# Will this change to a Trainium2 kernel pass its check?

The kernel runs 3 model parts in a row (gptneo, yuan, nllbd) on the 8 cores of one Trainium2 chip. It is written with Tile and Bass and kept as a source tree under src/, which a build step joins into one file. The check builds it, runs it in the instruction-level simulator with the race detector on, and compares the outputs with a reference. The source before the change passes.

## The change

~~~diff
--- a/src/common/kernel.py
+++ b/src/common/kernel.py
@@ -15,11 +15,14 @@
         self.lanes = [self.pe, self.act, self.dve, self.pool, self.sp]
         self.section, self.done = 0, None
         self.stream = Stream(self)
+        self.tables = {"exp": "natural_log_exp_and_others", "gelu": "gelu_apprx_tanh_and_others"}
     def lists(self, point, *tensors):
         self.done.setdefault((point.sem, point.value), []).extend(t[:] for t in tensors)
     def ends(self, point, *names):
         self.named.update(names)
         self.lists(point, *(self.arena.peek(n) for n in names))
+    def table(self, which):
+        self.nc.scalar.preload_act_table_set(self.tables[which])
     @contextmanager
     def stage(self, name):
         self.section += 1
--- a/src/common/stream.py
+++ b/src/common/stream.py
@@ -4,13 +4,12 @@
     def __init__(self, k):
         self.k = k
         self.sems = [k.tc.alloc_semaphore(f"load{i}") for i in range(RING)]
-        self.small_sems = {"act": k.tc.alloc_semaphore("small_act"), "pool": k.tc.alloc_semaphore("small_pool")}
+        self.groups = {}
         self.turn = 0
         self.restart()
     def restart(self):
         self.counts = [0] * RING
-        self.small_counts = {"act": 0, "pool": 0}
-    def load(self, name, source, part=None, after=()):
+    def load(self, name, source, part=None, after=(), run=None):
         k, slot = self.k, self.turn % RING
         self.turn += 1
         sem = self.sems[slot]
@@ -18,19 +17,18 @@
             k.sp.wait(Point(sem, self.counts[slot], k.section))
         k.sp.wait(*after)
         tensor = k.arena.peek(name)
-        k.nc.sync.dma_start(out=part(tensor) if part else tensor[:], in_=source).then_inc(sem, 16)
+        k.nc.sync.dma_start(out=part(tensor) if part else tensor[:], in_=source, max_dma_last_dim=run).then_inc(sem, 16)
         self.counts[slot] += 16
         point = Point(sem, self.counts[slot], k.section)
         k.lists(point, tensor)
         return point
-    def small(self, queue, *loads):
-        k, tensors, sem = self.k, {}, self.small_sems[queue]
-        engine = k.nc.scalar if queue == "act" else k.nc.gpsimd
+    def group(self, label, engine, loads):
+        k, tensors = self.k, {}
+        sem = self.groups[label] = k.tc.alloc_semaphore(label)
         for name, part, source in loads:
             t = tensors.setdefault(name, k.arena.peek(name))
             engine.dma_start(out=part(t), in_=source).then_inc(sem, 16)
-            self.small_counts[queue] += 16
-        point = Point(sem, self.small_counts[queue], k.section)
+        point = Point(sem, 16 * len(loads), k.section)
         k.lists(point, *tensors.values())
         return point
 
--- a/src/common/vectors.py
+++ b/src/common/vectors.py
@@ -18,13 +18,13 @@
             out.append((f"bias_rows{int(late)}", rows(at - EARLY_BIASES * late, n), k.ins[v].rearrange("(m p) -> m p", p=128)))
     return out
 def load_early(k):
-    return k.stream.small("act", *_loads(k, EARLY))
+    return k.stream.group("early", k.nc.scalar, _loads(k, EARLY))
 def load_late(k):
     ins, part = k.ins, lambda a, n: lambda t: t[:, a:a + n]
     loads = _loads(k, [v for v in (*GAINS, *BIASES) if v not in EARLY])
     loads += [("turn_row", part(0, 64), ins["yuan_cos"][:, :]), ("turn_row", part(64, 64), ins["yuan_sin"][:, :])]
     loads += [(t, part(0, n), ins[v].rearrange("(a n) -> a n", a=1)) for t, n, v in (("g_bd", 256, "gptneo_b_down"), ("n_bd", 128, "nllbd_b_down"))]
-    return k.stream.small("pool", *loads)
+    return k.stream.group("late", k.nc.gpsimd, loads)
 def spread_early(k, landed, ident, bank):
     nc, pe, dve = k.nc, k.pe, k.dve
     pe.wait(landed, ident)
--- /dev/null
+++ b/src/common/warm.py
@@ -0,0 +1,5 @@
+def run(k, bank, n):
+    for _ in range(n):
+        k.nc.tensor.matmul(out=k.bank(bank), lhsT=k.sb("zeros")[:, 0:128], rhs=k.sb("zeros")[:], start=True, stop=True, skip_group_check=True)
+    k.pe.mark(k.nc.tensor.matmul(out=k.bank(bank), lhsT=k.sb("zeros")[:, 0:128], rhs=k.sb("zeros")[:], start=True, stop=True, skip_group_check=True))
+
--- a/src/nllbd/cross.py
+++ b/src/nllbd/cross.py
@@ -2,9 +2,10 @@
 from src.nllbd import mixing
 from src.nllbd.config import CQ_BANK, CROSS_BANKS, CROSS_MIX, CROSS_TURN, MEM_TILES, TILES
 from src.nllbd.self_in import query
-def run(k, tiles):
+def run(k, tiles, landed):
     nc, pe, h = k.nc, k.pe, k.sb("n_h")
     out = k.bank(CQ_BANK)[:, 0:128]
+    pe.wait(landed)
     for t in range(TILES):
         pe.wait(tiles[t])
         m = nc.tensor.matmul(out=out, lhsT=k.sb("n_wcq")[:, t, :], rhs=h[:, t, :], start=t == 0, stop=t == TILES - 1)
--- a/src/nllbd/loads.py
+++ b/src/nllbd/loads.py
@@ -3,18 +3,28 @@
     out = {"nllbd_w_" + n: cols for n in ("q", "k", "v", "cq", "ck", "cv", "up")}
     out.update({"nllbd_b_" + n: vec for n in ("q", "k", "v", "cq", "ck", "cv", "up", "down")})
     return {**out, "nllbd_w_down": rows}
-def weights(k, after):
-    ins, load = k.ins, k.stream.load
-    tiled = lambda n: ins["nllbd_w_" + n].rearrange("(p k) n -> p k n", k=TILES)
-    line = lambda n: ins["nllbd_b_" + n].rearrange("(a n) -> a n", a=1)
-    load("n_mem", ins["nllbd_mem"].rearrange("(a p) n -> p a n", a=MEM_TILES), after=after)
-    for n in ("ck", "cv", "q", "k", "v"):
-        load("n_w" + n, tiled(n))
-    load("n_bo", line("o"))
-    load("n_wo", ins["nllbd_w_o"].rearrange("(k p) n -> p k n", p=128))
-    load("n_wcq", tiled("cq"))
-    load("n_bco", line("co"))
-    load("n_wco", ins["nllbd_w_co"].rearrange("(k p) n -> p k n", p=128))
-    load("n_up", tiled("up"))
-    load("n_down", ins["nllbd_w_down"].rearrange("(m p) n -> p m n", m=HIDDEN))
+def _tiled(k, names, after=()):
+    return [k.stream.load("n_w" + n, k.ins["nllbd_w_" + n].rearrange("(p k) n -> p k n", k=TILES), after=after) for n in names]
+def _line(k, name, v):
+    return k.stream.load(name, k.ins["nllbd_b_" + v].rearrange("(a n) -> a n", a=1))
+def _whole(k, name, v, n):
+    w = k.ins["nllbd_" + v].rearrange("(k p) n -> p k n", p=128)
+    return [k.stream.load(name, w[:, t, :], lambda x: x[:, t, :]) for t in range(n)]
+def memory(k, after):
+    k.sp.wait(*after)
+    _whole(k, "n_mem", "mem", MEM_TILES)
+def self_weights(k, after):
+    qkv = _tiled(k, ("q", "k", "v"), after)
+    line = _line(k, "n_bo", "o")
+    _tiled(k, ("ck", "cv"))
+    _whole(k, "n_wo", "w_o", TILES)
+    return qkv, line
+def cross_weights(k, after):
+    q, = _tiled(k, ("cq",), after)
+    line = _line(k, "n_bco", "co")
+    _whole(k, "n_wco", "w_co", TILES)
+    return q, line
+def mlp_weights(k, after):
+    up = k.stream.load("n_up", k.ins["nllbd_w_up"].rearrange("(p k) n -> p k n", k=TILES), after=after)
+    return up, _whole(k, "n_down", "w_down", HIDDEN)
 
--- a/src/nllbd/memory.py
+++ b/src/nllbd/memory.py
@@ -13,17 +13,16 @@
     for n in ("n_ck", "n_cv", "n_kp", "n_vp"):
         p = k.pool.mark(k.nc.gpsimd.memset(k.sb(n)[:], 0.0))
     return p
-def projected(k, ready, cleared):
+def projected(k):
     nc, memt = k.nc, k.sb("n_memt")
-    k.pe.wait(*ready)
     out = k.bank(CK_BANK)[:, 0:384]
     for t in range(TILES):
         m = nc.tensor.matmul(out=out, lhsT=k.sb("n_wck")[:, t, :], rhs=memt[:, t, :], start=t == 0, stop=t == TILES - 1)
     p = k.pe.mark(m)
     ck, b = k.sb("n_ck"), bias(k, "nllbd_b_ck")
-    k.dve.wait(p, cleared)
+    k.dve.wait(p)
     k.dve.mark(nc.vector.tensor_scalar(out=ck[0:64, 0, :], in0=out[0:64], scalar1=b[0:64], scalar2=None, op0=OP.add))
-    k.act.wait(p, cleared)
+    k.act.wait(p)
     k.act.mark(nc.scalar.activation(out=ck[64:128, 1, :], in_=out[64:128], func=FN.Identity, bias=b[64:128], scale=1.0))
     out = k.bank(CV_BANK)[:, 0:384].rearrange("p (a f) -> p a f", a=MEM_TILES)
     for a in range(MEM_TILES):
--- a/src/nllbd/mlp.py
+++ b/src/nllbd/mlp.py
@@ -2,9 +2,10 @@
 from src.common.vectors import bias
 from src.common.kinds import FN, OP
 from src.nllbd.config import DOWN_BANKS, HIDDEN, TILES, UP_BANKS
-def up(k, tiles):
+def up(k, tiles, landed):
     nc, pe, h, hid, w, b = k.nc, k.pe, k.sb("n_h"), k.sb("n_hid"), k.sb("n_up"), bias(k, "nllbd_b_up")
     points = []
+    pe.wait(landed)
     for m in range(HIDDEN):
         out = k.bank(UP_BANKS[m // 2])[:, m % 2 * 128:m % 2 * 128 + 128]
         for t in range(TILES):
@@ -21,11 +22,11 @@
                     k.dve.wait(p)
                     points.append(k.dve.mark(nc.vector.tensor_scalar(out=hid[:, j, :], in0=source, scalar1=bj, scalar2=0.0, op0=OP.add, op1=OP.max)))
     return points
-def down(k, ready):
+def down(k, ready, landed):
     nc, hid, w, part = k.nc, k.sb("n_hid"), k.sb("n_down"), k.sb("n_part")
     for c, bank in enumerate(DOWN_BANKS):
         for m in range(HIDDEN):
-            k.pe.wait(ready[m])
+            k.pe.wait(ready[m], landed[m])
             i = nc.tensor.matmul(out=k.bank(bank), lhsT=hid[:, m, :], rhs=w[:, m, c * 512:c * 512 + 512], start=m == 0, stop=m == HIDDEN - 1)
         out = part[:, 4 * c:4 * c + 4, :].rearrange("p a b -> p (a b)")
         evac.copy(k, k.dve if c == 0 else k.act, out, k.bank(bank), k.pe.mark(i))
--- a/src/nllbd/residual.py
+++ b/src/nllbd/residual.py
@@ -4,15 +4,19 @@
 def begin(k):
     for c, out in enumerate(banks(k)):
         x = k.sb("y1")[:, 2 * c:2 * c + 2, :].rearrange("p r f -> p (r f)")
-        k.nc.tensor.matmul(out=out, lhsT=k.sb("ident")[:], rhs=x, start=True, stop=False, skip_group_check=True)
-def add_bias(k, line):
+        m = k.nc.tensor.matmul(out=out, lhsT=k.sb("ident")[:], rhs=x, start=True, stop=False, skip_group_check=True)
+    return k.pe.mark(m)
+def add_bias(k, line, landed):
+    k.pe.wait(landed)
     for c, out in enumerate(banks(k)):
         k.nc.tensor.matmul(out=out, lhsT=k.sb("ones")[:], rhs=k.sb(line)[:, c * 512:c * 512 + 512], start=False, stop=False, skip_group_check=True)
 def add_projected(k, box, weights):
     mix, w, points = k.sb(box), k.sb(weights), []
     for c, out in enumerate(banks(k)):
         for t in range(TILES):
+            if c == 0 and t == 1:
+                come = k.pe.mark(m)
             m = k.nc.tensor.matmul(out=out, lhsT=mix[:, t, :], rhs=w[:, t, c * 512:c * 512 + 512], start=False, stop=t == TILES - 1, skip_group_check=True)
         points.append(k.pe.mark(m))
-    return points
+    return come, points
 
--- a/src/nllbd/self_in.py
+++ b/src/nllbd/self_in.py
@@ -4,24 +4,25 @@
 def query(k, source, name, ready):
     k.dve.wait(ready)
     return k.dve.mark(k.nc.vector.tensor_scalar(out=k.sb("n_q")[:], in0=source, scalar1=bias(k, name), scalar2=SCALE, op0=OP.add, op1=OP.mult))
-def run(k, tiles, cleared):
+def run(k, tiles, landed):
     nc, pe, act, h = k.nc, k.pe, k.act, k.sb("n_h")
     banks = [k.bank(b)[:, 0:128] for b in QKV_BANKS]
     done = []
     for i, n in enumerate("qkv"):
         w = k.sb("n_w" + n)
+        pe.wait(landed[i])
         for t in range(TILES):
             pe.wait(tiles[t])
             a, b = (h, w) if n == "v" else (w, h)
             m = nc.tensor.matmul(out=banks[i], lhsT=a[:, t, :], rhs=b[:, t, :], start=t == 0, stop=t == TILES - 1)
         done.append(pe.mark(m))
     q = query(k, banks[0], "nllbd_b_q", done[0])
-    act.wait(done[1], cleared)
+    act.wait(done[1])
     b = bias(k, "nllbd_b_k")
     for i in range(2):
         own = slice(i * 64, i * 64 + 64)
         kp = act.mark(nc.scalar.activation(out=k.sb("n_kp")[own, i, :], in_=banks[1][own], func=FN.Identity, bias=b[own], scale=1.0))
-    k.dve.wait(done[2], cleared)
+    k.dve.wait(done[2])
     for i in range(2):
         own = slice(i * 64, i * 64 + 64)
         vp = k.dve.mark(nc.vector.tensor_copy(out=k.sb("n_vp")[:, i, own], in_=banks[2][:, own]))
--- a/src/schedule.py
+++ b/src/schedule.py
@@ -25,19 +25,21 @@
         small = vectors.load_early(k)
         ident = consts.make(k)
         late = vectors.load_late(k)
+        k.table("exp")
+        y_loads.out_weights(k)
         spread = vectors.spread_early(k, small, ident, TURN_BANKS[1])
         h = g_norm.run(k, landed, spread, ident)
+        k.table("gelu")
         hid = up.run(k, h, ups)
+        k.table("exp")
         vectors.spread_late(k, late, TURN_BANKS[0])
         down.run(k, hid, downs)
     x.swap(k.arena.peek("parts0")[:], k.arena.peek("g_part")[:])
     with k.stage("gptneo_sum"):
         reduce.run(k)
     x.gather(k.arena.peek("y0")[:], k.arena.peek("g_ys")[:])
-    nc.gpsimd.dma_start(out=outs[0][:, :].rearrange("p (r f) -> p r f", r=8), in_=k.arena.peek("y0")[:])
     with k.stage("yuan"):
         landed = [y_loads.cache(k, "k", c, ()) for c in range(CHUNKS)]
-        y_loads.out_weights(k)
         free, turned = {}, []
         for c in range(2):
             turned.append(keys.turn_chunk(k, c, landed[c], free))
@@ -47,6 +49,7 @@
         k.pool.wait(projected)
         k.pool.mark(nc.gpsimd.memset(k.sb("y_spad")[:], 0.0))
         cleared = k.pool.mark(nc.gpsimd.memset(k.sb("y_blk")[:], 0.0))
+        memory.clear(k)
         kept = []
         for c in range(CHUNKS):
             if c + 2 < CHUNKS:
@@ -55,7 +58,7 @@
             if c % 4 == 3:
                 kept += scores.keep(k, c // 4, scored, cleared)
         landed = [y_loads.cache(k, "v", c, (turned[c][1],)) for c in range(CHUNKS)]
-        n_loads.weights(k, (scored,))
+        n_loads.memory(k, (projected,))
         normed, diag = soften.rows(k, kept, new)
         weights = soften.columns(k, normed, cleared)
         values.begin(k, v, diag)
@@ -74,30 +77,34 @@
         values.finish(k, 1, mixed)
     x.gather(k.arena.peek("mix")[:, :, 1, :], k.arena.peek("y_mt")[:, 1, :])
     with k.stage("yuan_out"):
-        cleared = memory.clear(k)
-        turned = memory.turned(k)
+        memory.turned(k)
         out.run(k, 1)
-        memory.projected(k, turned, cleared)
     x.gather(k.arena.peek("y1")[64:128], k.arena.peek("y_ys1")[:])
-    nc.gpsimd.dma_start(out=outs[1][:, :].rearrange("p (r f) -> p r f", r=8), in_=k.arena.peek("y1")[:])
     with k.stage("nllbd_self"):
         x1 = k.sb("y1")
+        come = residual.begin(k)
+        qkv, line = n_loads.self_weights(k, (come,))
         tiles = rows.normed(k, [x1[:, 2 * c:2 * c + 2, :].rearrange("p r f -> p (r f)") for c in range(2)], "a", [None, None])
-        residual.begin(k)
-        residual.add_bias(k, "n_bo")
         self_mix.mask(k)
-        self_mix.run(k, *self_in.run(k, tiles, None))
+        self_mix.run(k, *self_in.run(k, tiles, qkv))
+        residual.add_bias(k, "n_bo", line)
     x.gather(k.arena.peek("mixa")[:], k.arena.peek("n_mt")[:])
+    with k.stage("nllbd_memory"):
+        memory.projected(k)
     with k.stage("nllbd_cross"):
-        ready = residual.add_projected(k, "mixa", "n_wo")
+        come, ready = residual.add_projected(k, "mixa", "n_wo")
+        q, line = n_loads.cross_weights(k, (come,))
         tiles = rows.normed(k, residual.banks(k), "c", ready)
-        cross.run(k, tiles)
-        residual.add_bias(k, "n_bco")
+        cross.run(k, tiles, q)
+        residual.add_bias(k, "n_bco", line)
+    nc.sync.dma_start(out=outs[0][:, :].rearrange("p (r f) -> p r f", r=8), in_=k.arena.peek("y0")[:])
     x.gather(k.arena.peek("mixc")[:], k.arena.peek("n_mt")[:])
     with k.stage("nllbd_mlp"):
-        ready = residual.add_projected(k, "mixc", "n_wco")
+        come, ready = residual.add_projected(k, "mixc", "n_wco")
+        w_up, w_down = n_loads.mlp_weights(k, (come,))
         tiles = rows.normed(k, residual.banks(k), "m", ready)
-        mlp.down(k, mlp.up(k, tiles))
+        mlp.down(k, mlp.up(k, tiles, w_up), w_down)
+    nc.sync.dma_start(out=outs[1][:, :].rearrange("p (r f) -> p r f", r=8), in_=k.arena.peek("y1")[:])
     x.swap(k.arena.peek("parts1")[:], k.arena.peek("n_part")[:])
     with k.stage("nllbd_sum"):
         finish.add_up(k)
--- a/src/yuan/loads.py
+++ b/src/yuan/loads.py
@@ -2,9 +2,10 @@
 def shards(cols, heads):
     return {"yuan_w_q": cols, "yuan_w_k": cols, "yuan_w_v": cols, "yuan_w_o": cols, "yuan_k_past": heads, "yuan_v_past": heads}
 def weights(k):
-    return [k.stream.load("y_w" + n, k.ins["yuan_w_" + n].rearrange("(p k) n -> p k n", k=TILES)) for n in "qkv"]
+    return [k.stream.load("y_w" + n, k.ins["yuan_w_" + n].rearrange("(p k) n -> p k n", k=TILES), run=512) for n in "qkv"]
 def out_weights(k):
-    return k.stream.load("y_wo", k.ins["yuan_w_o"].rearrange("(k e) n -> e k n", e=128))
+    w = k.ins["yuan_w_o"].rearrange("(k e) n -> e k n", e=128)
+    return k.stream.group("heads", k.nc.scalar, [("y_wo", lambda t, j=j: t[:, j, :], w[:, j, :]) for j in range(TILES)])
 def cache(k, which, c, after):
     source = k.ins[f"yuan_{which}_past"].rearrange("(c n b) h (s r) e -> c (b h s) n (r e)", c=CHUNKS, n=PAIRS, r=4)
     return k.stream.load(f"y_kv{c}", source[c], after=after)
~~~

## Review

The diff moves loads, clears and waits across the stages of src/schedule.py, drops cleared and ready from memory.projected, and drops cleared from self_in.run. Which stage order, exchanges and arena reads does the unchanged schedule set around those hunks, so that every moved load can be placed against its readers?

~~~text
$ cat -n src/schedule.py | sed -n '1,80p'
1	from src.common import consts, vectors
2	from src.common.exchange import Exchange
3	from src.common.kernel import Kernel
4	from src.gptneo import down, loads as g_loads, norm as g_norm, plan as g_plan, reduce, up
5	from src.gptneo.config import TURN_BANKS
6	from src.nllbd import cross, finish, loads as n_loads, memory, mlp, plan as n_plan, residual, rows, self_in, self_mix
7	from src.yuan import keys, loads as y_loads, norm as y_norm, out, plan as y_plan, project, rope, scores, soften, values
8	from src.yuan.config import CHUNKS
9	def shards(cols, rows, vec):
10	    heads = (None, cols[1], None, None)
11	    return {**g_loads.shards(cols, rows, vec), **y_loads.shards(cols, heads), **n_loads.shards(cols, rows, vec)}
12	def run(tc, ins, outs, stack):
13	    k = Kernel(tc, ins, outs, stack)
14	    nc = tc.nc
15	    consts.place(k.arena)
16	    vectors.place(k.arena)
17	    g_plan.place(k.arena)
18	    y_plan.place(k.arena)
19	    n_plan.place(k.arena)
20	    x = Exchange(k, stack, ["parts0", "y0", "mix", "y1", "mixa", "mixc", "parts1", "y2"], 10)
21	    with k.stage("gptneo"):
22	        landed = g_loads.inputs(k)
23	        ups, downs = g_loads.weights(k)
24	        y_loads.weights(k)
25	        small = vectors.load_early(k)
26	        ident = consts.make(k)
27	        late = vectors.load_late(k)
28	        spread = vectors.spread_early(k, small, ident, TURN_BANKS[1])
29	        h = g_norm.run(k, landed, spread, ident)
30	        hid = up.run(k, h, ups)
31	        vectors.spread_late(k, late, TURN_BANKS[0])
32	        down.run(k, hid, downs)
33	    x.swap(k.arena.peek("parts0")[:], k.arena.peek("g_part")[:])
34	    with k.stage("gptneo_sum"):
35	        reduce.run(k)
36	    x.gather(k.arena.peek("y0")[:], k.arena.peek("g_ys")[:])
37	    nc.gpsimd.dma_start(out=outs[0][:, :].rearrange("p (r f) -> p r f", r=8), in_=k.arena.peek("y0")[:])
38	    with k.stage("yuan"):
39	        landed = [y_loads.cache(k, "k", c, ()) for c in range(CHUNKS)]
40	        y_loads.out_weights(k)
41	        free, turned = {}, []
42	        for c in range(2):
43	            turned.append(keys.turn_chunk(k, c, landed[c], free))
44	        tiles, root = y_norm.run(k)
45	        qk, v, projected = project.run(k, tiles, root)
46	        qt, new = rope.run(k, qk)
47	        k.pool.wait(projected)
48	        k.pool.mark(nc.gpsimd.memset(k.sb("y_spad")[:], 0.0))
49	        cleared = k.pool.mark(nc.gpsimd.memset(k.sb("y_blk")[:], 0.0))
50	        kept = []
51	        for c in range(CHUNKS):
52	            if c + 2 < CHUNKS:
53	                turned.append(keys.turn_chunk(k, c + 2, landed[c + 2], free))
54	            scored = scores.chunk(k, c, turned[c][0], qt)
55	            if c % 4 == 3:
56	                kept += scores.keep(k, c // 4, scored, cleared)
57	        landed = [y_loads.cache(k, "v", c, (turned[c][1],)) for c in range(CHUNKS)]
58	        n_loads.weights(k, (scored,))
59	        normed, diag = soften.rows(k, kept, new)
60	        weights = soften.columns(k, normed, cleared)
61	        values.begin(k, v, diag)
62	        for c in range(4):
63	            mixed = values.chunk(k, c, landed[c], weights)
64	        values.finish(k, 0, mixed)
65	    x.gather(k.arena.peek("mix")[:, :, 0, :], k.arena.peek("y_mt")[:, 0, :])
66	    with k.stage("yuan_mid"):
67	        for c in (4, 5):
68	            values.chunk(k, c, landed[c], weights)
69	        out.run(k, 0)
70	    x.gather(k.arena.peek("y1")[0:64], k.arena.peek("y_ys0")[:])
71	    with k.stage("yuan_late"):
72	        for c in (6, 7):
73	            mixed = values.chunk(k, c, landed[c], weights)
74	        values.finish(k, 1, mixed)
75	    x.gather(k.arena.peek("mix")[:, :, 1, :], k.arena.peek("y_mt")[:, 1, :])
76	    with k.stage("yuan_out"):
77	        cleared = memory.clear(k)
78	        turned = memory.turned(k)
79	        out.run(k, 1)
80	        memory.projected(k, turned, cleared)
~~~

The schedule lines gave the order: exchanges lie between stages, and line 58 loads every nllbd weight after scored. The diff's Kernel hunk adds self.tables and a table method beside lists, ends and stage, which stay as they are. How do src/common/kernel.py's done map and stage exits order the accesses once a wait on cleared or landed is dropped or added?

~~~text
$ cat -n src/common/kernel.py | sed -n '1,75p'
1	from contextlib import contextmanager
2	from src.common.arena import Arena
3	from src.common.banks import Banks
4	from src.common.lane import Lane
5	from src.common.stream import Stream
6	class Kernel:
7	    def __init__(self, tc, ins, outs, stack):
8	        nc = tc.nc
9	        self.tc, self.nc, self.ins, self.outs = tc, nc, ins, outs
10	        self.arena, self.banks = Arena(nc, stack), Banks(nc)
11	        self.sb, self.bank, self.half = self.arena.__getitem__, self.banks.floats, self.banks.halves
12	        self.pe, self.act = Lane(tc, "pe", nc.tensor), Lane(tc, "act", nc.scalar)
13	        self.dve, self.pool = Lane(tc, "dve", nc.vector), Lane(tc, "pool", nc.gpsimd)
14	        self.sp = Lane(tc, "sp", nc.sync)
15	        self.lanes = [self.pe, self.act, self.dve, self.pool, self.sp]
16	        self.section, self.done = 0, None
17	        self.stream = Stream(self)
18	    def lists(self, point, *tensors):
19	        self.done.setdefault((point.sem, point.value), []).extend(t[:] for t in tensors)
20	    def ends(self, point, *names):
21	        self.named.update(names)
22	        self.lists(point, *(self.arena.peek(n) for n in names))
23	    @contextmanager
24	    def stage(self, name):
25	        self.section += 1
26	        self.done, self.named = {}, set()
27	        for lane in self.lanes:
28	            lane.restart(self.section)
29	        self.stream.restart()
30	        self.arena.used.clear()
31	        self.banks.used.clear()
32	        with self.tc.tile_critical(name=name, done=self.done):
33	            yield
34	            last = [(lane.sem, lane.count) for lane in self.lanes if lane.count]
35	            used = [self.arena.peek(n) for n in sorted(self.arena.used - self.named)] + [self.banks.banks[i] for i in sorted(self.banks.used)]
36	            for key in last:
37	                self.done.setdefault(key, []).extend(t[:] for t in used)
~~~

The schedule named consts.place, vectors.place, g_plan.place, y_plan.place and n_plan.place as the placing calls, but printed no offsets. Where are the tiles of the arena placed in src/, and at what sizes and offsets?

~~~text
$ grep -rnE 'arena\.|def (place|peek|put|at|over)|\.place\(' src
src/gptneo/plan.py:2:def place(arena):
src/gptneo/plan.py:3:    arena.plan("flow", 0, ("g_up", [128, 16, 1024], BF), ("g_down", [128, 8, 2048], BF))
src/gptneo/plan.py:4:    arena.plan("work", 0, ("g_x", [128, 2048], BF), ("g_xn", [128, 2048], BF), ("g_h", [128, 16, 128], BF), ("g_stat", [128, 28], F32))
src/gptneo/plan.py:5:    arena.plan("work", 4 * 1024, ("g_part", [128, 8, 256], BF), ("g_hid", [128, 8, 128], BF))
src/gptneo/plan.py:6:    arena.plan("work", 15 * 1024, ("g_ys", [128, 256], BF))
src/gptneo/plan.py:7:    arena.plan("mail", 0, ("parts0", [128, 8, 256], BF), ("y0", [128, 8, 256], BF))
src/nllbd/plan.py:3:def place(arena):
src/nllbd/plan.py:4:    arena.plan("keys", 0, *((f"n_w{n}", [128, 8, 128], BF) for n in ("q", "k", "v", "cq", "ck", "cv")), ("n_wo", [128, 8, 1024], BF),
src/nllbd/plan.py:6:    arena.plan("near", 0, ("n_mem", [128, 3, 1024], BF), ("n_memt", [128, 8, 384], BF), ("n_ck", [128, 2, 384], BF), ("n_cv", [128, 3, 2, 128], BF),
src/nllbd/plan.py:8:    arena.plan("flow", 0, ("n_xn", [128, 1024], BF), ("n_h", [128, 8, 128], BF), ("n_q", [128, 128], BF), ("n_e", [128, 2, 384], F32), ("n_p", [128, 2, 384], BF),
src/nllbd/plan.py:11:    arena.plan("mail", 16 * KB, ("mixa", [128, 8, 128], BF), ("mixc", [128, 8, 128], BF), ("parts1", [128, 8, 128], BF), ("y2", [128, 8, 128], BF))
src/schedule.py:15:    consts.place(k.arena)
src/schedule.py:16:    vectors.place(k.arena)
src/schedule.py:17:    g_plan.place(k.arena)
src/schedule.py:18:    y_plan.place(k.arena)
src/schedule.py:19:    n_plan.place(k.arena)
src/schedule.py:33:    x.swap(k.arena.peek("parts0")[:], k.arena.peek("g_part")[:])
src/schedule.py:36:    x.gather(k.arena.peek("y0")[:], k.arena.peek("g_ys")[:])
src/schedule.py:37:    nc.gpsimd.dma_start(out=outs[0][:, :].rearrange("p (r f) -> p r f", r=8), in_=k.arena.peek("y0")[:])
src/schedule.py:65:    x.gather(k.arena.peek("mix")[:, :, 0, :], k.arena.peek("y_mt")[:, 0, :])
src/schedule.py:70:    x.gather(k.arena.peek("y1")[0:64], k.arena.peek("y_ys0")[:])
src/schedule.py:75:    x.gather(k.arena.peek("mix")[:, :, 1, :], k.arena.peek("y_mt")[:, 1, :])
src/schedule.py:81:    x.gather(k.arena.peek("y1")[64:128], k.arena.peek("y_ys1")[:])
src/schedule.py:82:    nc.gpsimd.dma_start(out=outs[1][:, :].rearrange("p (r f) -> p r f", r=8), in_=k.arena.peek("y1")[:])
src/schedule.py:90:    x.gather(k.arena.peek("mixa")[:], k.arena.peek("n_mt")[:])
src/schedule.py:96:    x.gather(k.arena.peek("mixc")[:], k.arena.peek("n_mt")[:])
src/schedule.py:101:    x.swap(k.arena.peek("parts1")[:], k.arena.peek("n_part")[:])
src/schedule.py:104:    x.gather(k.arena.peek("y2")[:], k.arena.peek("n_ys")[:])
src/schedule.py:107:    nc.sync.dma_start(out=outs[2][:, :], in_=k.arena.peek("n_out")[:])
src/common/arena.py:30:    def peek(self, name):
src/common/stream.py:20:        tensor = k.arena.peek(name)
src/common/stream.py:30:            t = tensors.setdefault(name, k.arena.peek(name))
src/common/consts.py:4:def place(arena):
src/common/consts.py:5:    arena.plan("fixed", 0, ("ident_f", [128, 128], F32), ("ident", [128, 128], BF), ("eighth", [128, 128], BF), ("fold", [128, 64], F32),
src/common/vectors.py:8:def place(arena):
src/common/vectors.py:9:    arena.plan("fixed", 4 * 1024, ("gains_b", [128, 96], BF), ("gains", [128, 96], F32), ("bias_rows0", [8, 128], BF), ("bias_rows1", [10, 128], BF),
src/common/exchange.py:6:            replica_groups=EVERY, shared_outs=[k.arena.peek(name)[:] for name in boxes], sems=sends))
src/common/kernel.py:11:        self.sb, self.bank, self.half = self.arena.__getitem__, self.banks.floats, self.banks.halves
src/common/kernel.py:22:        self.lists(point, *(self.arena.peek(n) for n in names))
src/common/kernel.py:30:        self.arena.used.clear()
(51 lines in all)
~~~

The grep for placing calls showed the regions keys, near, flow, work, mail and fixed with some offsets, while kernel.py lines 34 to 37 attach a stage's used tiles to its last lane counts. Which tiles, with sizes and offsets, does each region hold in the gptneo, yuan and nllbd plans, and which share bytes?

~~~text
$ grep -rnE 'arena\.plan|\], (BF|F32)\)|KB|RING|alloc_semaphore|\(" ?(keys|near|flow|work|mail|fixed)' src
src/gptneo/plan.py:3:    arena.plan("flow", 0, ("g_up", [128, 16, 1024], BF), ("g_down", [128, 8, 2048], BF))
src/gptneo/plan.py:4:    arena.plan("work", 0, ("g_x", [128, 2048], BF), ("g_xn", [128, 2048], BF), ("g_h", [128, 16, 128], BF), ("g_stat", [128, 28], F32))
src/gptneo/plan.py:5:    arena.plan("work", 4 * 1024, ("g_part", [128, 8, 256], BF), ("g_hid", [128, 8, 128], BF))
src/gptneo/plan.py:6:    arena.plan("work", 15 * 1024, ("g_ys", [128, 256], BF))
src/gptneo/plan.py:7:    arena.plan("mail", 0, ("parts0", [128, 8, 256], BF), ("y0", [128, 8, 256], BF))
src/nllbd/plan.py:2:KB = 1024
src/nllbd/plan.py:4:    arena.plan("keys", 0, *((f"n_w{n}", [128, 8, 128], BF) for n in ("q", "k", "v", "cq", "ck", "cv")), ("n_wo", [128, 8, 1024], BF),
src/nllbd/plan.py:5:               ("n_wco", [128, 8, 1024], BF), ("n_up", [128, 8, 512], BF), ("n_down", [128, 4, 1024], BF), ("n_bo", [1, 1024], BF), ("n_bco", [1, 1024], BF))
src/nllbd/plan.py:6:    arena.plan("near", 0, ("n_mem", [128, 3, 1024], BF), ("n_memt", [128, 8, 384], BF), ("n_ck", [128, 2, 384], BF), ("n_cv", [128, 3, 2, 128], BF),
src/nllbd/plan.py:7:               ("n_kp", [128, 2, 128], BF), ("n_vp", [128, 2, 128], BF))
src/nllbd/plan.py:8:    arena.plan("flow", 0, ("n_xn", [128, 1024], BF), ("n_h", [128, 8, 128], BF), ("n_q", [128, 128], BF), ("n_e", [128, 2, 384], F32), ("n_p", [128, 2, 384], BF),
src/nllbd/plan.py:9:               ("n_pt", [128, 6, 128], BF), ("n_mt", [128, 128], BF), ("n_hid", [128, 4, 128], BF), ("n_part", [128, 8, 128], BF), ("n_ys", [128, 128], BF),
src/nllbd/plan.py:10:               ("n_out", [128, 1024], BF), ("n_stat", [128, 32], F32))
src/nllbd/plan.py:11:    arena.plan("mail", 16 * KB, ("mixa", [128, 8, 128], BF), ("mixc", [128, 8, 128], BF), ("parts1", [128, 8, 128], BF), ("y2", [128, 8, 128], BF))
src/common/arena.py:3:KB = 1024
src/common/arena.py:5:    "flow": 64 * KB,
src/common/arena.py:6:    "keys": 64 * KB,
src/common/arena.py:7:    "near": 32 * KB,
src/common/arena.py:8:    "mail": 24 * KB,
src/common/arena.py:9:    "work": 16 * KB,
src/common/arena.py:10:    "fixed": 7 * KB,
src/common/banks.py:4:        self.banks = [nc.alloc_psum_tensor(f"bank{i}", [128, 512], F32) for i in range(8)]
src/common/stream.py:2:RING = 12
src/common/stream.py:6:        self.sems = [k.tc.alloc_semaphore(f"load{i}") for i in range(RING)]
src/common/stream.py:7:        self.small_sems = {"act": k.tc.alloc_semaphore("small_act"), "pool": k.tc.alloc_semaphore("small_pool")}
src/common/stream.py:11:        self.counts = [0] * RING
src/common/stream.py:14:        k, slot = self.k, self.turn % RING
src/common/lane.py:8:        self.engine, self.sem = engine, tc.alloc_semaphore(name)
src/common/consts.py:5:    arena.plan("fixed", 0, ("ident_f", [128, 128], F32), ("ident", [128, 128], BF), ("eighth", [128, 128], BF), ("fold", [128, 64], F32),
src/common/consts.py:6:               ("mask", [128, 256], BF), ("ones", [1, 128], BF), ("zeros", [128, 512], BF), ("eps", [128, 2], F32))
src/common/vectors.py:9:    arena.plan("fixed", 4 * 1024, ("gains_b", [128, 96], BF), ("gains", [128, 96], F32), ("bias_rows0", [8, 128], BF), ("bias_rows1", [10, 128], BF),
src/common/vectors.py:10:               ("biases", [128, 18], F32), ("turn_row", [1, 128], BF), ("turn", [128, 128], F32), ("g_bd", [1, 256], BF), ("n_bd", [1, 128], BF))
src/yuan/plan.py:3:KB = 1024
src/yuan/plan.py:5:    arena.plan("flow", 0, *((f"y_kv{c}", [128, PAIRS, 512], BF) for c in range(CHUNKS)))
src/yuan/plan.py:6:    arena.plan("keys", 0, ("y_kt", [128, 64, 4, 128], BF))
src/yuan/plan.py:7:    arena.plan("near", 0, *((f"y_w{n}", [128, 16, 256], BF) for n in "qkvo"))
src/yuan/plan.py:8:    arena.plan("work", 0, ("y_h", [128, 16, 128], BF), ("y_qk", [128, 4, 2, 64], F32), ("y_t1", [128, 4, 2, 64], F32), ("y_t2", [128, 4, 2, 64], F32),
src/yuan/plan.py:9:               ("y_rot", [128, 4, 2, 64], BF), ("y_qt", [128, 64, 2, 2], BF), ("y_dg", [128, 2, 128], BF), ("y_pe", [128, 4, 2, 32], F32),
src/yuan/plan.py:10:               ("y_pn", [128, 4, 2, 2, 32], BF), ("y_mt", [128, 2, 128], BF), ("y_vnew", [128, 2, 128], BF))
src/yuan/plan.py:11:    arena.plan("work", 0, ("y_spad", [128, 4, 128], F32), ("y_blk", [128, 64, 4, 4], BF), ("y_ys0", [64, 256], BF), ("y_ys1", [64, 256], BF))
(43 lines in all)
~~~

The plans put n_mem, n_memt, n_ck, n_cv, n_kp and n_vp below 16 KB of near, over y_wq and y_wk, and y_wo at 24 KB; nllbd weights lie in keys over y_kt. Which config banks do residual, rows, memory and self_in use, so that the early residual.begin and the nllbd_memory stage can be checked for shared PSUM?

~~~text
$ grep -rnE 'BANK|bank\(|half\(|mail' src/nllbd
src/nllbd/self_in.py:3:from src.nllbd.config import QKV_BANKS, SCALE, TILES
src/nllbd/self_in.py:9:    banks = [k.bank(b)[:, 0:128] for b in QKV_BANKS]
src/nllbd/mixing.py:11:        points.append(evac.copy(k, k.dve if g == 0 else k.act, out, k.half(turn_banks[g])[:, 0:n * 128], p))
src/nllbd/mixing.py:13:    out, terms = k.bank(mix_bank)[:, 0:128], []
src/nllbd/self_mix.py:3:from src.nllbd.config import SELF_BANK, SELF_MIX, SELF_TURN
src/nllbd/self_mix.py:5:    k.nc.tensor.matmul(out=k.bank(SELF_BANK)[:, 0:256], lhsT=k.sb("ident")[:], rhs=k.sb("mask")[:], start=True, stop=False)
src/nllbd/self_mix.py:7:    s, e, p = k.bank(SELF_BANK)[:, 0:256], k.sb("n_e"), k.sb("n_p")
src/nllbd/cross.py:3:from src.nllbd.config import CQ_BANK, CROSS_BANKS, CROSS_MIX, CROSS_TURN, MEM_TILES, TILES
src/nllbd/cross.py:7:    out = k.bank(CQ_BANK)[:, 0:128]
src/nllbd/cross.py:13:    s = [k.bank(b)[:, 0:384] for b in CROSS_BANKS]
src/nllbd/config.py:5:ROW_BANKS = (0, 1)
src/nllbd/config.py:6:TURN_BANKS = (2, 3)
src/nllbd/config.py:7:MEM_BANKS = (4, 5, 6)
src/nllbd/config.py:8:CK_BANK, CV_BANK = 7, 4
src/nllbd/config.py:9:QKV_BANKS = (4, 5, 6)
src/nllbd/config.py:10:SELF_BANK, SELF_TURN, SELF_MIX = 7, 2, 3
src/nllbd/config.py:11:CQ_BANK, CROSS_BANKS, CROSS_TURN, CROSS_MIX = 6, (4, 5), (2, 3), 7
src/nllbd/config.py:12:UP_BANKS, DOWN_BANKS, SUM_BANK = (4, 5), (6, 7), 4
src/nllbd/mlp.py:4:from src.nllbd.config import DOWN_BANKS, HIDDEN, TILES, UP_BANKS
src/nllbd/mlp.py:9:        out = k.bank(UP_BANKS[m // 2])[:, m % 2 * 128:m % 2 * 128 + 128]
src/nllbd/mlp.py:16:                source, bj = k.bank(UP_BANKS[m // 2])[:, j % 2 * 128:j % 2 * 128 + 128], b[:, j:j + 1]
src/nllbd/mlp.py:26:    for c, bank in enumerate(DOWN_BANKS):
src/nllbd/mlp.py:29:            i = nc.tensor.matmul(out=k.bank(bank), lhsT=hid[:, m, :], rhs=w[:, m, c * 512:c * 512 + 512], start=m == 0, stop=m == HIDDEN - 1)
src/nllbd/mlp.py:31:        evac.copy(k, k.dve if c == 0 else k.act, out, k.bank(bank), k.pe.mark(i))
src/nllbd/rows.py:4:from src.nllbd.config import TILES, TURN_BANKS
src/nllbd/rows.py:10:    low = turn.blocks(k, TURN_BANKS[0], [xn[:, t::TILES] for t in range(4)])
src/nllbd/rows.py:11:    high = turn.blocks(k, TURN_BANKS[1], [xn[:, t::TILES] for t in range(4, 8)])
src/nllbd/rows.py:13:    return turn.scaled_dve(k, TURN_BANKS[0], h, g[:, 0:4], b[:, 0:4], low) + turn.scaled_act(k, TURN_BANKS[1], h[:, 4:8, :], g[:, 4:8], b[:, 4:8], high)
src/nllbd/plan.py:11:    arena.plan("mail", 16 * KB, ("mixa", [128, 8, 128], BF), ("mixc", [128, 8, 128], BF), ("parts1", [128, 8, 128], BF), ("y2", [128, 8, 128], BF))
src/nllbd/memory.py:4:from src.nllbd.config import CK_BANK, CV_BANK, MEM_BANKS, MEM_TILES, TILES
src/nllbd/memory.py:8:        p = turn.blocks(k, MEM_BANKS[a], [mem[:, a, t::TILES] for t in range(TILES)])
src/nllbd/memory.py:10:        points.append(evac.copy(k, lane, memt[:, :, a * 128:a * 128 + 128], k.half(MEM_BANKS[a]).rearrange("p (t r) -> p t r", t=TILES), p))
src/nllbd/memory.py:19:    out = k.bank(CK_BANK)[:, 0:384]
src/nllbd/memory.py:28:    out = k.bank(CV_BANK)[:, 0:384].rearrange("p (a f) -> p a f", a=MEM_TILES)
src/nllbd/finish.py:3:from src.nllbd.config import SUM_BANK
src/nllbd/finish.py:6:    total = k.bank(SUM_BANK)[:, 0:128]
src/nllbd/residual.py:1:from src.nllbd.config import ROW_BANKS, TILES
src/nllbd/residual.py:3:    return [k.bank(b) for b in ROW_BANKS]
~~~

Residual lies in banks 0 and 1, and the printed nllbd bank constants otherwise run from 2 to 7, so begin before rows.normed and memory.projected before cross share no bank with it. How do the lanes wait, mark and restart, where does the yuan mail plan put mix and y1 against y0, and which engine marks projected?

~~~text
$ grep -rnE '"mail"|def (wait|mark|restart)|wait_ge|then_inc|section|\.count|class Point|projected|"y1"|sem_clear|preload|load_act' src
src/gptneo/plan.py:7:    arena.plan("mail", 0, ("parts0", [128, 8, 256], BF), ("y0", [128, 8, 256], BF))
src/nllbd/plan.py:11:    arena.plan("mail", 16 * KB, ("mixa", [128, 8, 128], BF), ("mixc", [128, 8, 128], BF), ("parts1", [128, 8, 128], BF), ("y2", [128, 8, 128], BF))
src/nllbd/memory.py:16:def projected(k, ready, cleared):
src/nllbd/residual.py:6:        x = k.sb("y1")[:, 2 * c:2 * c + 2, :].rearrange("p r f -> p (r f)")
src/nllbd/residual.py:11:def add_projected(k, box, weights):
src/schedule.py:20:    x = Exchange(k, stack, ["parts0", "y0", "mix", "y1", "mixa", "mixc", "parts1", "y2"], 10)
src/schedule.py:45:        qk, v, projected = project.run(k, tiles, root)
src/schedule.py:47:        k.pool.wait(projected)
src/schedule.py:70:    x.gather(k.arena.peek("y1")[0:64], k.arena.peek("y_ys0")[:])
src/schedule.py:80:        memory.projected(k, turned, cleared)
src/schedule.py:81:    x.gather(k.arena.peek("y1")[64:128], k.arena.peek("y_ys1")[:])
src/schedule.py:82:    nc.gpsimd.dma_start(out=outs[1][:, :].rearrange("p (r f) -> p r f", r=8), in_=k.arena.peek("y1")[:])
src/schedule.py:84:        x1 = k.sb("y1")
src/schedule.py:92:        ready = residual.add_projected(k, "mixa", "n_wo")
src/schedule.py:98:        ready = residual.add_projected(k, "mixc", "n_wco")
src/common/arena.py:8:    "mail": 24 * KB,
src/common/stream.py:10:    def restart(self):
src/common/stream.py:11:        self.counts = [0] * RING
src/common/stream.py:17:        if self.counts[slot]:
src/common/stream.py:18:            k.sp.wait(Point(sem, self.counts[slot], k.section))
src/common/stream.py:21:        k.nc.sync.dma_start(out=part(tensor) if part else tensor[:], in_=source).then_inc(sem, 16)
src/common/stream.py:22:        self.counts[slot] += 16
src/common/stream.py:23:        point = Point(sem, self.counts[slot], k.section)
src/common/stream.py:31:            engine.dma_start(out=part(t), in_=source).then_inc(sem, 16)
src/common/stream.py:33:        point = Point(sem, self.small_counts[queue], k.section)
src/common/lane.py:2:class Point(NamedTuple):
src/common/lane.py:5:    section: int
src/common/lane.py:9:        self.section, self.count, self.seen = 0, 0, {}
src/common/lane.py:10:    def restart(self, section):
src/common/lane.py:11:        self.section, self.count, self.seen = section, 0, {}
src/common/lane.py:12:    def mark(self, instruction):
src/common/lane.py:13:        instruction.then_inc(self.sem, 1)
src/common/lane.py:14:        self.count += 1
src/common/lane.py:15:        return Point(self.sem, self.count, self.section)
src/common/lane.py:16:    def wait(self, *points):
src/common/lane.py:18:            if p is not None and p.section == self.section and self.seen.get(p.sem.num, 0) < p.value:
src/common/lane.py:19:                self.engine.wait_ge(p.sem, p.value)
src/common/kernel.py:16:        self.section, self.done = 0, None
src/common/kernel.py:25:        self.section += 1
src/common/kernel.py:28:            lane.restart(self.section)
(42 lines in all)
~~~

Lane.wait skips points of another section and marks count per section; the mail offsets of mix and y1 are not among the 40 printed lines, none of which marks projected, so both questions stay open. The diff allocates semaphores inside a stage and adds max_dma_last_dim and preload_act_table_set. Where does lib/concourse define these, and tile_critical with its done map?

~~~text
$ grep -rnE 'def (tile_critical|alloc_semaphore|preload_act_table_set|free_semaphore)|max_dma_last_dim|gelu_apprx_tanh_and_others|natural_log_exp_and_others|critical.*done|sem_clear.*crit' lib/concourse
(library or docs, not printed)
~~~

The grep showed in lib/concourse/tile_rust.pyi alloc_semaphore at line 734 and tile_critical at 849, max_dma_last_dim typed with None allowed in bass_primitives_rust.pyi line 410, and both table names in act_sets.py. What do lines 849 onward of tile_rust.pyi demand of done entries, of waits at the boundary and of semaphores reused across criticals?

~~~text
$ cat -n lib/concourse/tile_rust.pyi | sed -n '849,928p'
(library or docs, not printed)
~~~

Those stub lines give only the signature of tile_critical and no rule for its done map or its semaphores. The diff leaves loads unwaited inside their stage and lets n_wo, n_mem and n_down have several done entries. What do the docs say of done, and of semaphores between criticals?

~~~text
$ grep -rnE 'done=|`done`|done entr|fresh=|fresh semaphore|tile_critical.*(semaphore|clear|wait)|tc\.alloc_semaphore|alloc_semaphore\(' docs
(library or docs, not printed)
~~~

The grep pointed to the Critical sections part of docs/trainium-docs/programming-models/02-tile.md, where lines 135 to 173 cover done, values counted from section entry and drains. What exactly must done cover there: order of accesses inside a section to a listed tile, several keys per tile, and overlapping placed tiles that different engines touch at different points?

~~~text
$ cat -n docs/trainium-docs/programming-models/02-tile.md | sed -n '134,175p'
(library or docs, not printed)
~~~

The Tile page answered: with done=, Tile makes body accesses that depend on a tile listed by an earlier section wait for its listed values, orders aliases (tensors that alloc_sbuf_tensor_at placed on shared bytes under different names) at a section's edges, accepts several keys per tile and rebases counts per section, while the kernel must order accesses within one body. So y_wq and y_wk against n_mem and memory.clear inside yuan rest on projected. Where, and after which reads of y_wq and y_wk, is projected marked, and where does mail put y0's neighbours?

~~~text
$ grep -rnE '"mail"|"mix", \[|y_w|def run|pe\.mark|k\.pe\.wait|return .*(point|done|proj|v)|nc\.tensor\.matmul|for .* in' src/yuan
src/yuan/norm.py:6:def run(k):
src/yuan/norm.py:9:    low = turn.blocks(k, TURN_BANKS[0], [x[:, t::TILES] for t in range(8)])
src/yuan/norm.py:10:    high = turn.blocks(k, TURN_BANKS[1], [x[:, t::TILES] for t in range(8, 16)])
src/yuan/values.py:7:    k.pe.wait(v_ready, dg_ready)
src/yuan/values.py:8:    for half in range(2):
src/yuan/values.py:9:        for i in range(2):
src/yuan/values.py:10:            k.nc.tensor.matmul(out=bank(k, half)[:, :, :, i], lhsT=k.sb("y_vnew")[:, i, :],
src/yuan/values.py:15:    k.pe.wait(landed, *weights)
src/yuan/values.py:16:    for n in range(PAIRS):
src/yuan/values.py:17:        for a in range(4):
src/yuan/values.py:19:            m = k.nc.tensor.matmul(out=out[:, c % HALF * PAIRS + n].rearrange("e b h -> e (b h)"), lhsT=v[:, n, a * 128:a * 128 + 128],
src/yuan/values.py:21:    p = k.pe.mark(m)
src/yuan/values.py:26:    return evac.copy(k, k.dve, out, bank(k, half), ready)
src/yuan/project.py:3:def run(k, tiles, root):
src/yuan/project.py:5:    h, w = k.sb("y_h"), [k.sb("y_w" + n) for n in "qkv"]
src/yuan/project.py:7:    for t in range(TILES):
src/yuan/project.py:9:        for i in range(3):
src/yuan/project.py:10:            m = nc.tensor.matmul(out=out[i], lhsT=h[:, t, :], rhs=w[i][:, t, :], start=t == 0 and i != 1, stop=t == TILES - 1, skip_group_check=True)
src/yuan/project.py:11:    done, r = pe.mark(m), k.sb("y_stat")[:, 2:3]
src/yuan/project.py:12:    k.ends(done, "y_wq", "y_wk", "y_wv")
src/yuan/project.py:17:    return qk, v, done
src/yuan/rope.py:4:def run(k, ready):
src/yuan/rope.py:6:    qk, t1, t2, rot, stat, angle = (k.sb(n) for n in ("y_qk", "y_t1", "y_t2", "y_rot", "y_stat", "turn"))
src/yuan/rope.py:7:    cos, sin = (angle[:, a:a + 64].unsqueeze(1).unsqueeze(1).broadcast_to([128, 4, 2, 64]) for a in (0, 64))
src/yuan/rope.py:13:    k.pe.wait(turned)
src/yuan/rope.py:14:    q = turn.blocks(k, Q_BANK, [rot[:, i].rearrange("p a b -> p (a b)") for i in range(2)])
src/yuan/rope.py:18:    for i in range(2):
src/yuan/plan.py:5:    arena.plan("flow", 0, *((f"y_kv{c}", [128, PAIRS, 512], BF) for c in range(CHUNKS)))
src/yuan/plan.py:7:    arena.plan("near", 0, *((f"y_w{n}", [128, 16, 256], BF) for n in "qkvo"))
src/yuan/plan.py:14:    arena.plan("mail", 8 * KB, ("mix", [128, 8, 2, 128], BF), ("y1", [128, 8, 256], BF))
src/yuan/soften.py:8:    fresh, top, low, gap, total = (stat[:, a:a + 2] for a in (4, 6, 8, 10, 12))
src/yuan/soften.py:10:    for a in range(4):
src/yuan/soften.py:11:        m = nc.tensor.matmul(out=s[:, a].rearrange("p h s -> p (h s)"), lhsT=spad[:, a, :], rhs=k.sb("fold")[:], start=a == 0, stop=a == 3, skip_group_check=True)
src/yuan/soften.py:12:    dve.wait(pe.mark(m), new)
src/yuan/soften.py:19:    for i in range(2):
src/yuan/soften.py:26:    for i in range(2):
src/yuan/soften.py:29:    for i in range(2):
src/yuan/soften.py:34:    k.pe.wait(ready)
src/yuan/soften.py:35:    back = turn.blocks(k, BACK_BANK, [pn[:, a].rearrange("p b h s -> p (b h s)") for a in range(4)])
src/yuan/soften.py:38:    for q in range(4):
(63 lines in all)
~~~

project.py lines 7 to 12 mark projected on the PE after the q, k and v matmuls and end y_wq, y_wk and y_wv there; mail holds mix and y1 from 8 KB, clear of y0. Does another ends call or a leftover use of cleared list the moved tiles at a wrong point, and are the loads' constants imported?

~~~text
$ grep -rnE 'ends\(|cleared|import.*(MEM_TILES|HIDDEN)|^(MEM_TILES|HIDDEN|TILES|CHUNKS).*=|def turn_chunk|"y_wo"|"y_kt"' src
src/gptneo/down.py:2:from src.gptneo.config import DOWN_BANKS, HIDDEN
src/gptneo/down.py:15:    k.ends(done[-1], "g_down")
src/gptneo/config.py:1:TILES = 16
src/gptneo/config.py:2:HIDDEN = 8
src/gptneo/up.py:3:from src.gptneo.config import HIDDEN, TILES, UP_BANKS, UP_CHUNK
src/gptneo/up.py:16:    k.ends(done[-1], "g_up")
src/gptneo/loads.py:1:from src.gptneo.config import HIDDEN, TILES, UP_CHUNK
src/nllbd/self_in.py:7:def run(k, tiles, cleared):
src/nllbd/self_in.py:19:    act.wait(done[1], cleared)
src/nllbd/self_in.py:24:    k.dve.wait(done[2], cleared)
src/nllbd/cross.py:3:from src.nllbd.config import CQ_BANK, CROSS_BANKS, CROSS_MIX, CROSS_TURN, MEM_TILES, TILES
src/nllbd/config.py:1:TILES = 8
src/nllbd/config.py:2:MEM_TILES = 3
src/nllbd/config.py:3:HIDDEN = 4
src/nllbd/mlp.py:4:from src.nllbd.config import DOWN_BANKS, HIDDEN, TILES, UP_BANKS
src/nllbd/memory.py:4:from src.nllbd.config import CK_BANK, CV_BANK, MEM_BANKS, MEM_TILES, TILES
src/nllbd/memory.py:16:def projected(k, ready, cleared):
src/nllbd/memory.py:24:    k.dve.wait(p, cleared)
src/nllbd/memory.py:26:    k.act.wait(p, cleared)
src/nllbd/loads.py:1:from src.nllbd.config import HIDDEN, MEM_TILES, TILES
src/schedule.py:49:        cleared = k.pool.mark(nc.gpsimd.memset(k.sb("y_blk")[:], 0.0))
src/schedule.py:56:                kept += scores.keep(k, c // 4, scored, cleared)
src/schedule.py:60:        weights = soften.columns(k, normed, cleared)
src/schedule.py:77:        cleared = memory.clear(k)
src/schedule.py:80:        memory.projected(k, turned, cleared)
src/common/kernel.py:20:    def ends(self, point, *names):
src/yuan/config.py:1:TILES = 16
src/yuan/config.py:2:CHUNKS = 8
src/yuan/values.py:22:    k.ends(p, f"y_kv{c}")
src/yuan/project.py:12:    k.ends(done, "y_wq", "y_wk", "y_wv")
src/yuan/plan.py:6:    arena.plan("keys", 0, ("y_kt", [128, 64, 4, 128], BF))
src/yuan/soften.py:32:def columns(k, ready, cleared):
src/yuan/soften.py:40:        lane.wait(cleared)
src/yuan/scores.py:7:    nc, kt, qt, out = k.nc, k.sb("y_kt"), k.sb("y_qt"), bank(k, c // HALF)
src/yuan/scores.py:16:        k.ends(p, "y_kt")
src/yuan/scores.py:18:def keep(k, half, scored, cleared):
src/yuan/scores.py:23:        lane.wait(cleared)
src/yuan/loads.py:7:    return k.stream.load("y_wo", k.ins["yuan_w_o"].rearrange("(k e) n -> e k n", e=128))
src/yuan/out.py:4:    nc, mix, wo, out = k.nc, k.sb("mix"), k.sb("y_wo"), k.bank(OUT_BANKS[half])[0:64, 0:256]
src/yuan/keys.py:4:def turn_chunk(k, c, landed, free):
(42 lines in all)
~~~

The last grep showed that lines 24 and 26 of memory.py and lines 19 and 24 of self_in.py are the nllbd waits on cleared, and the diff edits all four; loads.py line 1 imports its constants; no nllbd ends call was printed, though the list was cut at 40 of 42. The remaining question is whether the changed kernel passes.

## Verdict

1. The change spreads the nllbd loads over stages, moves memory.clear and memory.projected, loads y_wo early, and takes group semaphores inside gptneo.
2. Keys: the weights were loaded in yuan after scored, over y_kt. They now load in later stages, where SP first waits for come, a PE mark behind every matmul that reads y_kt. In the stage, PE waits on landed for q, k, v, n_bo, n_wcq, n_bco, n_up and n_down; n_wck, n_wcv and n_wco are read one stage later and n_wo two stages later, through done.
3. Near: n_mem and the cleared tiles lie below 16 KB, over y_wq and y_wk. Both wait for projected, which project.py lines 7 to 12 mark after all three products. The dropped cleared waits now cross a section, where kernel.py lines 34 to 37 list the tiles. y_wo at 24 KB shares no printed nllbd tile.
4. PSUM: residual keeps banks 0 and 1; the other nllbd stages use 2 to 7, so the early begin and nllbd_memory do not overwrite it.
5. Counts: self_weights makes 14 loads (3+1+2+8) on 12 semaphores; stream.py lines 17 and 18 wait before reuse. Sections rebase counts.
6. Queues: come precedes PE's waits on landed, so no cycle appears.
7. y0 (4 to 8 KB) and y1 (12 to 16 KB) keep their bytes until the late output.
8. Open, weighed as unlikely: preload_act_table_set and in-stage allocation being refused; no body was read. The weightiest risk, step 3, is closed.

Forecast: passes.

## The check

~~~text
tile_stack_gptneo_yuan_nllbd.py: 46 modules, 1036 lines
Relative error of output 0 in the simulator: 2.825e-03
Relative error of output 1 in the simulator: 4.056e-03
Relative error of output 2 in the simulator: 6.613e-03
1 passed
~~~

## What the pass rests on

The check passed, with relative errors of 2.825e-03, 4.056e-03 and 6.613e-03. The change moves the q, k and v weight loads into the stage that reads them, where the Tile page leaves order inside one body to the kernel. Is pe.wait(landed[i]) in src/nllbd/self_in.py what orders the PE reads after those loads?

self_weights issues the DMA loads of n_wq, n_wk and n_wv on the sync queue inside nllbd_self, the stage in which self_in.run multiplies with them. Tile adds no wait between instructions of one body, and the waits on tiles cover the normed rows and not the weights. Without pe.wait(landed[i]) nothing that was read orders the PE matmuls after these DMA writes, so the race detector should report the DMA write and the matmul read, whether or not the bytes happen to arrive in time.

~~~diff
--- a/src/nllbd/self_in.py
+++ b/src/nllbd/self_in.py
@@ -10,7 +10,6 @@
     done = []
     for i, n in enumerate("qkv"):
         w = k.sb("n_w" + n)
-        pe.wait(landed[i])
         for t in range(TILES):
             pe.wait(tiles[t])
             a, b = (h, w) if n == "v" else (w, h)
~~~

The build should succeed and the simulator likely stops with a RaceCondition between the DMA write and the matmul read of n_wq, n_wk or n_wv; if the bytes come late, an uninitialized or conflicting read may be reported first.

~~~text
tile_stack_gptneo_yuan_nllbd.py: 46 modules, 1035 lines
E   concourse.bass_interp.WorkerRaceCondition: Worker process crashed during simulation: 1 (exit code 1), 2 (exit code 1), 3 (exit code 1), 4 (exit code 1), 5 (exit code 1), 6 (exit code 1), 7 (exit code 1), 8 (exit code 1)
E   Worker 1 raised bass_rust.RaceCondition: Single-core race (core 0)
E   READ(timed_kernel/n_wq_157) without proper synchronization with prior op WRITE(timed_kernel/n_wq_157) that updates load4 to 64, but this READ only waited on load4 >= 48. The prior op is SDMA packets on HWDGE queue of SP (qSPDynamicHW) engines 0,1,2,3,4,5,6,7,8,9,10,11,12,13,14,15 (#40 on engine 0).
E   Prior Instruction I-1865 :  SP DMACopy wait:S[pe]>=29 out=[dt.bfloat16@timed_kernel/n_wq_157_set:[[1024, 128], [1, 1024]]] in=[dt.bfloat16@nllbd_w_q_set:[[1024, 128], [1, 1024]]] queue=qSPDynamicHW mode=Copy oob_is_err=True cce_op=AluOpType.bypass single_packet=False ant_dge_precooked=True  update:S[load4]+=16 layer=timed_kernel
E   Current Instruction I-1920 :  PE Matmult wait:S[dve]>=95 out=[dt.float32@bank4_set:[[512, 128], [1, 128]]] in=[dt.bfloat16@timed_kernel/n_h_176_set:[[1024, 128], [1, 128]], dt.bfloat16@timed_kernel/n_wq_157_set:[[1024, 128], [1, 128]]] start_tensor_calc=True stop_tensor_calc=False tile_size=(128, 128) tile_position=(0, 0)  layer=timed_kernel
E   Prior WRITE AP: PhysicalAccessPattern(ap=[[1024, 128], [1, 1024]], offset=0, dtype=dt.bfloat16, dynamic_ap_info=None, memref='timed_kernel/n_wq_157', memsetref='timed_kernel/n_wq_157_set', shape_register=None, bass_ap=None)
E   Current READ AP: PhysicalAccessPattern(ap=[[1024, 128], [1, 128]], offset=0, dtype=dt.bfloat16, dynamic_ap_info=None, memref='timed_kernel/n_wq_157', memsetref='timed_kernel/n_wq_157_set', shape_register=None, bass_ap=None)
E   Shadow view of prior WRITE:412
E   Shadow view of current READ:576
E   Prior Instruction Traceback:
E     File "test_sim_stack_gptneo_yuan_nllbd.py", line 1161, in test_tile_stack_gptneo_yuan_nllbd
E       _rtest()
E     File "test_sim_stack_gptneo_yuan_nllbd.py", line 867, in test_tile_stack_gptneo_yuan_nllbd
E       _ret = tile_stack_gptneo_yuan_nllbd_kernel(tc, ins, outs)
E     File "src/main.py:9, in tile_stack_gptneo_yuan_nllbd_kernel
E       schedule__run(tc, ins, outs, stack)
E     File "src/schedule.py:86, in schedule__run
E       qkv, line = nllbd_loads__self_weights(k, (come,))
E     File "src/nllbd/loads.py:17, in nllbd_loads__self_weights
E       qkv = nllbd_loads___tiled(k, ("q", "k", "v"), after)
E     File "src/nllbd/loads.py:7, in nllbd_loads___tiled
E       return [k.stream.load("n_w" + n, k.ins["nllbd_w_" + n].rearrange("(p k) n -> p k n", k=nllbd_config__TILES), after=after) for n in names]
E     File "src/common/stream.py:20, in load
E       k.nc.sync.dma_start(out=part(tensor) if part else tensor[:], in_=source, max_dma_last_dim=run).then_inc(sem, 16)
E   Current Instruction Traceback:
E     File "test_sim_stack_gptneo_yuan_nllbd.py", line 1161, in test_tile_stack_gptneo_yuan_nllbd
E       _rtest()
E     File "test_sim_stack_gptneo_yuan_nllbd.py", line 867, in test_tile_stack_gptneo_yuan_nllbd
E       _ret = tile_stack_gptneo_yuan_nllbd_kernel(tc, ins, outs)
E     File "src/main.py:9, in tile_stack_gptneo_yuan_nllbd_kernel
E       schedule__run(tc, ins, outs, stack)
E     File "src/schedule.py:89, in schedule__run
E       nllbd_self_mix__run(k, *nllbd_self_in__run(k, tiles, qkv))
E     File "src/nllbd/self_in.py:16, in nllbd_self_in__run
E       m = nc.tensor.matmul(out=banks[i], lhsT=a[:, t, :], rhs=b[:, t, :], start=t == 0, stop=t == nllbd_config__TILES - 1)
E   caused by RuntimeError: in instruction I-1920: OpDebugInfo(OpDebugInfoData { op_name: None, tensorizer_id: None, filename: Some("tile_stack_gptneo_yuan_nllbd.py"), lineno: Some(448), bass_funcname: Some("nllbd_self_in__run"), kernel_name: Some("test_tile_stack_gptneo_yuan_nllbd:timed_kernel"), 
E   (The other workers' errors are in this exception's `raised`, and on stderr.)
1 failed
~~~

## Why

The changed kernel passed, as forecast. In src/nllbd/loads.py, self_weights issues the DMA loads of n_wq, n_wk and n_wv on the sync queue inside nllbd_self, the stage whose PE matmuls read them; pe.wait(landed[i]) in src/nllbd/self_in.py makes PE wait for each load. With that line removed, worker 1 raised RaceCondition on n_wq: the load takes load4 to 64, while the matmul had waited only for load4 >= 48. That run took away all three waits and its printed race is on n_wq, so n_wk and n_wv are not isolated; nor are the other landed waits, come, or projected ahead of n_mem. In these runs, n_wq loaded in an earlier stage than its matmul held without a landed wait; loaded in the same stage, it held with that wait and raced without it.

Read before the verdict: src/schedule.py:1-80, src/common/kernel.py:1-75, lib/concourse/tile_rust.pyi:849-928, docs/trainium-docs/programming-models/02-tile.md:134-175.
